# Will this change to a Trainium2 kernel pass its check?

The kernel runs 3 model parts in a row (tinystar, lstm, stablelm) on the 8 cores of one Trainium2 chip. It is written with Tile and Bass and kept as a source tree under src/, which a build step joins into one file. The check builds it, runs it in the instruction-level simulator with the race detector on, and compares the outputs with a reference. The source before the change passes.

## The change

~~~diff
--- a/src/common/exchange.py
+++ b/src/common/exchange.py
@@ -2,18 +2,21 @@
 from concourse.libnrt import ArmIdentity, PhysicalAddress, logical_to_physical_core_id
 from concourse.replica_groups import get_dma_mask_from_physical
 from src.common.types import CORES, GROUP
-def route_to_first(arm):
-    rank = arm.logical % CORES
-    phys = logical_to_physical_core_id(arm.logical - rank, arm.node_id_4)
-    first = PhysicalAddress.from_phys(phys, arm.node_id_4)
-    return rank, first.pnc, first.rid, get_dma_mask_from_physical(arm.pa.phys, first.phys)
+def route(arm, to):
+    phys = logical_to_physical_core_id(arm.logical - arm.logical % CORES + to, arm.node_id_4)
+    target = PhysicalAddress.from_phys(phys, arm.node_id_4)
+    return target.pnc, target.rid, get_dma_mask_from_physical(arm.pa.phys, target.phys)
 def arriving_on_first():
     sums = {}
     for k in range(128):
-        rank, _, _, mask = route_to_first(arm := ArmIdentity(k, n=128))
-        sums.setdefault(arm.logical - rank, []).append(bin(mask).count("1"))
+        _, _, mask = route(arm := ArmIdentity(k, n=128), 0)
+        sums.setdefault(arm.logical - arm.logical % CORES, []).append(bin(mask).count("1"))
     (total,) = {sum(counts) for counts in sums.values()}
     return total
+def arriving_from_partner():
+    arms = [ArmIdentity(k, n=128) for k in range(128)]
+    (count,) = {bin(route(arm, arm.logical % CORES ^ 1)[2]).count("1") for arm in arms}
+    return count
 class Exchange:
     def __init__(self, core, outs=(), firsts=(), stream=None):
         self.core, self.outs, self.firsts, self.left = core, list(outs), list(firsts), len(outs) + len(firsts)
@@ -38,16 +41,34 @@
     def send_to_first(self, parts):
         cc = self.collective
         for arm in self.core.tc.SwitchCoreId([mybir.EngineType.Pool], n=128):
-            rank, pid, routing_id, mask = route_to_first(arm)
-            route = dict(pid=pid, routing_id=routing_id, dma_engine_mask=mask)
+            rank = arm.logical % CORES
+            pid, routing_id, mask = route(arm, 0)
             for n, mine in parts.items():
                 recv, local = cc.sems[2 * (len(self.outs) + n) : 2 * (len(self.outs) + n) + 2]
-                cc.remote_dma(self.firsts[n][1](rank), mine, remote_sem=recv, local_sem=local, **route)
+                at = dict(pid=pid, routing_id=routing_id, dma_engine_mask=mask)
+                cc.remote_dma(self.firsts[n][1](rank), mine, remote_sem=recv, local_sem=local, **at)
                 cc.wait_inc(local, bin(mask).count("1"), acquire_for_writing=[mine])
                 if rank == 0:
                     cc.wait_inc(recv, arriving_on_first(), acquire=[self.firsts[n][0]])
         for _ in parts:
             self._sent()
+class PairExchange:
+    def __init__(self, core, outs):
+        self.core, self.outs, self.left = core, list(outs), len(outs)
+        self.manager = core.tc.collective(replica_groups=GROUP, shared_outs=self.outs, sems=2 * self.left, stream="first", alternate_barrier_sems=True)
+        self.collective = self.manager.__enter__()
+    def send(self, mine, part):
+        cc = self.collective
+        recv, local = cc.sems[2 * part : 2 * part + 2]
+        for arm in self.core.tc.SwitchCoreId([mybir.EngineType.Pool], n=128):
+            pid, routing_id, mask = route(arm, arm.logical % CORES ^ 1)
+            cc.remote_dma(self.outs[part], mine, remote_sem=recv, local_sem=local, pid=pid, routing_id=routing_id, dma_engine_mask=mask)
+        sent = cc.wait_inc(local, arriving_from_partner(), acquire_for_writing=[mine])
+        arrived = cc.wait_inc(recv, arriving_from_partner(), acquire=[self.outs[part]])
+        self.left -= 1
+        if not self.left:
+            self.manager.__exit__(None, None, None)
+        return sent, arrived
 def store_on_first(core, engine, out, source):
     engine.dma_start(out=out, in_=source, cond=core.pid < 1)
 
--- a/src/common/plan.py
+++ b/src/common/plan.py
@@ -24,8 +24,9 @@
     *lstm.FIXED,
     *stablelm.FIXED,
 ])
-KEYS = lay(RING, [("ring", SLOT * SLOTS)])
+KEYS = lay(RING, [("ring", SLOT * (SLOTS + 1))])
 WORK = lay(KEYS, [("keys", 65536)])
+lay(RING + SLOT * SLOTS, tinystar.IN_RING, KEYS)
 lay(WORK, tinystar.WORK)
 lay(WORK, lstm.WORK + stablelm.WORK)
 GAP = RING + stablelm.GAP
--- a/src/common/ring.py
+++ b/src/common/ring.py
@@ -1,3 +1,3 @@
 SLOT = 9216
-SLOTS = 8
+SLOTS = 7
 
--- a/src/late.py
+++ b/src/late.py
@@ -1,7 +1,7 @@
 from src.stablelm.layer import Attention
 from src.tinystar import handover
 LATE = """
-    d0 r0 d1 k2  r1 p0 d2 k1  s r2 d3 k1 b1 b1  r3 b3 b1 b1 k2 b1 o d4 p2 r4 k4 d5 p3 r5 k4 b1  b1 p4 b1 b1
+    d0 r0 d1 k2  r1 p0 d2 k1  s r2 d3 k1 b1 b1  r3 b3 b1 b1 k2 b1 o d4 p2 r4 k4 d5 p3 r5 k3 b1  b1 p4 b1 b1
     b1 d6 m6 y b2 p5  d7 r7 p6 v c b1 p7
 """
 def late_layers(core, lstm, keys, angles, y0, outs):
--- a/src/loads.py
+++ b/src/loads.py
@@ -12,13 +12,16 @@
     kv1, q1, o1, up1, down1 = tinystar.loads(ins, 1)
     return [
         kv0, q0,
-        Gate("kv0"), o0, *up0, *down0[:2], kv1, *down0[2:], q1, *keys[:2],
-        Gate("kv1+"), o1, *up1, *down1, w_in, w_back, keys[2],
-        Gate("xt"), lstm_o, *keys[3:5], sq,
+        Gate("kv0"), o0, *up0, *down0,
+        Gate("h0"), kv1, q1, o1,
+        Gate("sums0"), up1[0],
+        Gate("kv1"), up1[1], *down1, w_in, w_back, keys[0],
+        Gate("h1"), *keys[1:4],
+        Gate("xt"), lstm_o, *keys[4:6], sq,
         Gate("state0"), sk,
-        Gate("state1"), keys[5],
-        Gate("state2"), sv, *keys[6:8],
-        Gate("state3"), *keys[8:12],
+        Gate("state1"), keys[6],
+        Gate("state2"), sv, *keys[7:9],
+        Gate("state3"), *keys[9:12],
         Gate("state4"), *keys[12:], *values[0:2],
         Gate("state5"), so, *values[2:],
     ]
--- a/src/lstm/plan.py
+++ b/src/lstm/plan.py
@@ -6,6 +6,6 @@
     ("y1_mine", 2048),
     ("y1", 4096),
 ]
-WEIGHTS = {"w_in": 36864, "w_back": 45056, "lstm_o": 53248}
+WEIGHTS = {"w_in": 46080, "w_back": 54272, "lstm_o": 62464}
 BANKS = {"gates": (0, 1, 3), "rows": (3, 1, 1)}
 
--- a/src/main.py
+++ b/src/main.py
@@ -3,6 +3,9 @@
 def input_shard_spec():
     columns = (None, ALL)
     return {
+        "tinystar_w_up": (None, None, "hbm"),
+        "tinystar_b_up": (None, "hbm"),
+        "tinystar_w_down": (None, "hbm", None),
         "lstm_w_o": columns,
         "lstm_b_o": (ALL,),
         "stablelm_w_q": columns,
--- a/src/schedule.py
+++ b/src/schedule.py
@@ -41,6 +41,8 @@
                 first.append(lstm_weights.turn_gate_biases(core, "up"))
             elif norm == "a1":
                 core.stable_gains.turn("total")
+            elif norm == "m1":
+                keys.turn_groups(1, "SS")
         x, lstm_input = tinystar.run(core, x, load_rest, idle)
         y0 = handover.round_output(core, x)
         lstm_input.send_first(y0)
--- a/src/stablelm/plan.py
+++ b/src/stablelm/plan.py
@@ -10,8 +10,8 @@
     ("spread_max", 512),
 ]
 SHARED = {"weight_sums": "smix_all", "y2_mine": "v_new", "smix": "spread_max"}
-WEIGHTS = {"sk": 0, "sv": 8192, "so": 55296, "sq": 63488}
-GAP, GAP_BYTES = 16384, 20480
+WEIGHTS = {"sk": 0, "sv": 8192, "so": 16384, "sq": 64512}
+GAP, GAP_BYTES = 24576, 20480
 EARLY = [
     ("sxn", 2048),
     ("sh", 4096),
--- a/src/tinystar/config.py
+++ b/src/tinystar/config.py
@@ -4,7 +4,7 @@
 KT = WIDTH // 128
 HEADS, HEAD = 12, 64
 PAIRS = HEADS // 2
-HIDDEN = 3072
+HIDDEN = 3072 // 2
 EPS = 1e-5
 SCALE = 0.125
 PHASES, PHASE_TOKENS = 4, 32
--- a/src/tinystar/ffn.py
+++ b/src/tinystar/ffn.py
@@ -1,52 +1,52 @@
+from src.common.exchange import PairExchange
 from src.common.matmul import accumulate
-from src.common.pipe import pipe
 from src.common.types import ACT, ALU, BF16, F32, P
 from src.tinystar.config import HIDDEN, KT, TOKENS, WIDTH
 from src.tinystar.output import HALVES
+from src.tinystar.weights import CHUNKS
 BLOCKS = HIDDEN // P
 PER_BANK = 3
-BANKS = 4
-def up(core, body, i, h, weights, hid, banks, group):
-    nc, bank = core.nc, banks[group % BANKS]
-    body.wait("tensor", "scalar", PER_BANK * (group + 1 - BANKS))
-    for n in range(PER_BANK):
-        j = PER_BANK * group + n
-        columns = weights[j // KT][:].rearrange("p k (q j) -> p k j q", j=KT)[:, :, j % KT, :]
-        last = accumulate(nc, bank[:, n, :], [(columns[:, k, :], h[:, k, :]) for k in range(KT)])
-    body.wait("scalar", "tensor", body.step("tensor", last))
-    for n in range(PER_BANK):
-        j = PER_BANK * group + n
-        bias = core.gains.at("b_up", HIDDEN // WIDTH * i + j // KT, j % KT)
-        body.step("scalar", nc.scalar.activation(hid[:, j, :], bank[:, n, :], ACT.Gelu_apprx_tanh, bias=bias))
-def down(core, body, i, weights, hid, bank, x, lo, hi, first):
+def open_exchange(core, i):
+    h = core.arena.tile("h_in", [P, KT, TOKENS], BF16, name=f"h_in{i}")
+    sums = core.arena.tile("partial_in", [P, WIDTH], F32, name=f"partial_in{i}")
+    return PairExchange(core, [h[:], sums[:]]), h, sums
+def up(core, i, h, weights, hid, role):
     nc = core.nc
-    for k in range(BLOCKS):
-        if first and k % PER_BANK == 0:
-            body.wait("tensor", "scalar", k + PER_BANK)
-        last = nc.tensor.matmul(bank[:], hid[:, k, :], weights[k // KT][:, k % KT, lo:hi], start=k == 0, stop=False)
-        if not first and k % KT == KT - 1:
-            body.step("tensor", last)
-            body.finished("tensor", weights[k // KT])
-    ones, bias = core.consts.ones[0:1, 0:TOKENS], core.rows.at("b_down", WIDTH * i + lo, hi - lo)
-    last = nc.tensor.matmul(bank[:], ones, bias, start=False, stop=True)
-    body.wait("vector", "tensor", body.step("tensor", last))
-    body.step("vector", nc.vector.tensor_tensor(x[:, lo:hi], x[:, lo:hi], bank[:], ALU.add))
-def feed_forward(core, i, x, h):
-    arena = core.arena
-    hid = arena.tile("hid", [P, BLOCKS, TOKENS], BF16, name=f"hid{i}")
-    ups = [core.stream.get(f"up{i}{j}", ahead=0) for j in range(HIDDEN // WIDTH)]
-    downs = [core.stream.get(f"down{i}{j}", ahead=0) for j in range(HIDDEN // WIDTH)]
-    banks = [arena.bank("up", [P, PER_BANK, TOKENS], F32, turn=n, name=f"up{i}_bank{n}") for n in range(BANKS)]
-    sums = [arena.bank("queries", [P, WIDTH // 2], F32, turn=n, name=f"down{i}_bank{n}") for n in range(2)]
-    with pipe(core, f"ffn{i}") as body:
-        for group in range(BLOCKS // PER_BANK):
-            up(core, body, i, h, ups, hid, banks, group)
-            if group % 2:
-                body.finished("tensor", ups[group // 2])
-        for n, (lo, hi) in enumerate(HALVES):
-            down(core, body, i, downs, hid, sums[n], x, lo, hi, n == 0)
-        body.finished("tensor", h, hid, core.consts.ones, core.rows.tile)
-        body.finished("scalar", core.gains.tile, *banks)
-        body.finished("vector", x, *sums)
+    for group in range(BLOCKS // PER_BANK):
+        bank = core.arena.bank(role, [P, PER_BANK, TOKENS], F32, turn=group, name=f"{role}{i}_bank{group}")
+        blocks = range(PER_BANK * group, PER_BANK * (group + 1))
+        for j in blocks:
+            columns = weights[j // KT][:].rearrange("p k (q j) -> p k j q", j=KT)[:, :, j % KT, :]
+            accumulate(nc, bank[:, j % PER_BANK, :], [(columns[:, k, :], h[:, k, :]) for k in range(KT)])
+        for j in blocks:
+            bias = core.gains.at("b_up", CHUNKS * i + j // KT, j % KT)
+            nc.scalar.activation(hid[:, j, :], bank[:, j % PER_BANK, :], ACT.Gelu_apprx_tanh, bias=bias)
+def down(core, i, weights, hid, role, half, bias=False):
+    lo, hi = HALVES[half]
+    bank = core.arena.bank(role, [P, WIDTH // 2], F32, turn=half, name=f"{role}{i}_bank{half}")
+    pairs = [(hid[:, k, :], weights[k // KT][:, k % KT, lo:hi]) for k in range(BLOCKS)]
+    if bias:
+        pairs.insert(0, (core.consts.ones[0:1, 0:TOKENS], core.rows.at("b_down", WIDTH * i + lo, hi - lo)))
+    accumulate(core.nc, bank[:], pairs)
+    return bank
+def feed_forward(core, i, x, h, exchange, h_in, sums_in):
+    arena, nc = core.arena, core.nc
+    core.stream.open(f"h{i}", exchange.send(h[:], 0))
+    own, other = (arena.tile("hid", [P, BLOCKS, TOKENS], BF16, at=3072 * n, name=f"hid{i}{n}") for n in range(2))
+    ups = [core.stream.get(f"up{i}{j}", ahead=0) for j in range(CHUNKS)]
+    downs = [core.stream.get(f"down{i}{j}", ahead=0) for j in range(CHUNKS)]
     core.stream.run_ahead(4)
+    up(core, i, h, ups, own, "up")
+    up(core, i, h_in, ups, other, "up_in")
+    partial = arena.tile("partial", [P, WIDTH], F32, name=f"partial{i}")
+    for half, copy in enumerate((nc.vector.tensor_copy, nc.scalar.copy)):
+        lo, hi = HALVES[half]
+        copy(partial[:, lo:hi], down(core, i, downs, other, "down_in", half)[:])
+    core.stream.open(f"sums{i}", exchange.send(partial[:], 1))
+    banks = [down(core, i, downs, own, "down", half, bias=True) for half in range(2)]
+    core.stream.run_ahead(4)
+    for half, (lo, hi) in enumerate(HALVES):
+        nc.vector.tensor_tensor(x[:, lo:hi], x[:, lo:hi], banks[half][:], ALU.add)
+        if half == 0:
+            nc.vector.tensor_tensor(x[:], x[:], sums_in[:], ALU.add)
 
--- a/src/tinystar/layer.py
+++ b/src/tinystar/layer.py
@@ -5,7 +5,7 @@
 from src.tinystar.config import HEAD, HEADS, LAYERS, TOKENS, WIDTH
 from src.tinystar.handover import Input
 from src.tinystar.project import keys_and_values, normed, queries
-from src.tinystar.ffn import feed_forward
+from src.tinystar.ffn import feed_forward, open_exchange
 from src.tinystar.output import attention_output
 def load_tokens(core, ins):
     raw = core.arena.tile("x_first", [P, WIDTH], BF16, name="x_first")
@@ -35,21 +35,22 @@
             core.nc.scalar.copy(x[:], raw[:])
             qt, kt = padded(core)
         keys_and_values(core, i, h, every, exchange)
+        exchange, h_in, sums_in = open_exchange(core, i)
         core.warm(3, "turn_keys")
         queries(core, i, h, qt)
         attention = Attention(core, i, qt, kt)
         if i == 0:
             core.consts.cast("step", "spread", "split")
-            core.stream.start("up01")
+            core.stream.start("up00")
             load_rest()
         attention.take(every)
         mix = attention.run()
         attention_output(core, i, x, mix)
+        idle(f"m{i}")
+        h = normed(core, x, i, "g_m", "b_m", f"m{i}")
+        feed_forward(core, i, x, h, exchange, h_in, sums_in)
         if i == LAYERS - 1:
             lstm_input = Input(core)
-        idle(f"m{i}")
-        h = normed(core, x, i, "g_m", "b_m", f"m{i}")
-        feed_forward(core, i, x, h)
         idle(f"a{i + 1}")
     return x, lstm_input
 
--- a/src/tinystar/plan.py
+++ b/src/tinystar/plan.py
@@ -13,6 +13,7 @@
     ("rows", 9728),
     ("wkv", 1536),
 ]
+IN_RING = [("h_in", 1536), ("partial", 3072), ("partial_in", 3072)]
 SHARED = {"const_raw": "hid", "kv": "mixed", "x_first": "mix", "gains_rows": "x", "y0t": "hid"}
 BANKS = {
     "wide": (0, 2, 2),
@@ -21,5 +22,8 @@
     "narrow": (4, 1, 3),
     "total": (7, 1, 1),
     "up": (4, 1, 4),
+    "up_in": (0, 1, 4),
+    "down_in": (4, 1, 2),
+    "down": (6, 1, 2),
 }
 
~~~

## Review

The diff keeps KEYS where it was, eight slots past RING, and lays tinystar.IN_RING at RING + SLOT * SLOTS, where ring slot 7 used to be. This look at src/common/plan.py asks how lay places tiles, what base RING has, and which other tiles are placed relative to RING.

~~~text
$ cat -n src/common/plan.py | sed -n '1,70p'
1	from src.common.ring import SLOT, SLOTS
2	from src.lstm import plan as lstm
3	from src.stablelm import plan as stablelm
4	from src.tinystar import plan as tinystar
5	SBUF_BYTES = 192 * 1024
6	BANK_BYTES = 2048
7	SPOTS = {}
8	BANKS = tinystar.BANKS | lstm.BANKS | stablelm.BANKS
9	def lay(first, table, limit=SBUF_BYTES):
10	    for name, size in table:
11	        assert name not in SPOTS and first % 32 == 0, name
12	        SPOTS[name] = (first, size)
13	        first += size
14	    assert first <= limit, f"{table[-1][0]} ends at {first}, {first - limit} bytes too far"
15	    return first
16	RING = lay(0, [
17	    ("fixed", 32),
18	    ("consts", 2688),
19	    ("gains", 384),
20	    ("stable_gains", 128),
21	    ("angles", 32),
22	    ("rows_late", 2560),
23	    ("small", 1024),
24	    *lstm.FIXED,
25	    *stablelm.FIXED,
26	])
27	KEYS = lay(RING, [("ring", SLOT * SLOTS)])
28	WORK = lay(KEYS, [("keys", 65536)])
29	lay(WORK, tinystar.WORK)
30	lay(WORK, lstm.WORK + stablelm.WORK)
31	GAP = RING + stablelm.GAP
32	lay(GAP, stablelm.EARLY, GAP + stablelm.GAP_BYTES)
33	lay(GAP, stablelm.LATE, GAP + stablelm.GAP_BYTES)
34	for table in (tinystar.SHARED, stablelm.SHARED):
35	    for spot, owner in table.items():
36	        SPOTS[spot] = SPOTS[owner]
~~~

The page showed RING placed after the fixed tiles and a ring of SLOT * SLOTS bytes. By the diff that length stays eight times SLOT and IN_RING lies inside the eighth slot, so bytes there depend on who else uses ring offsets. This grep asks which lines read SLOTS, WEIGHTS, Gate, open, start and run_ahead.

~~~text
$ grep -rnE 'SLOTS?\b|WEIGHTS|Gate|\.open\(|\.start\(|run_ahead|turn_groups|SPOTS|GAP' src
src/tinystar/handover.py:29:        self.core.stream.open("xt", self.send(0, self.exchange, 0))
src/tinystar/layer.py:43:            core.stream.start("up01")
src/tinystar/project.py:29:    core.stream.open(f"kv{i}", exchange.send(mine[:], "R (j m) f -> S (R m) j f", sizes={"m": 16}))
src/tinystar/ffn.py:51:    core.stream.run_ahead(4)
src/schedule.py:22:        core.stream.start("q0")
src/schedule.py:49:        keys.turn_groups(2)
src/common/arena.py:1:from src.common.plan import BANKS, BANK_BYTES, SPOTS
src/common/arena.py:9:        first, size = SPOTS[spot]
src/common/stream.py:2:from src.common.ring import SLOT, SLOTS
src/common/stream.py:10:class Gate:
src/common/stream.py:23:    def run_ahead(self, count):
src/common/stream.py:25:            if self.next == len(self.items) or (isinstance(self.items[self.next], Gate) and self.items[self.next].name not in self.marks):
src/common/stream.py:29:        self.start(name)
src/common/stream.py:30:        self.run_ahead(ahead)
src/common/stream.py:35:        if isinstance(item, Gate):
src/common/stream.py:39:            spot, at = "ring", self.slot % SLOTS * SLOT
src/common/plan.py:1:from src.common.ring import SLOT, SLOTS
src/common/plan.py:7:SPOTS = {}
src/common/plan.py:11:        assert name not in SPOTS and first % 32 == 0, name
src/common/plan.py:12:        SPOTS[name] = (first, size)
src/common/plan.py:27:KEYS = lay(RING, [("ring", SLOT * SLOTS)])
src/common/plan.py:31:GAP = RING + stablelm.GAP
src/common/plan.py:32:lay(GAP, stablelm.EARLY, GAP + stablelm.GAP_BYTES)
src/common/plan.py:33:lay(GAP, stablelm.LATE, GAP + stablelm.GAP_BYTES)
src/common/plan.py:36:        SPOTS[spot] = SPOTS[owner]
src/common/ring.py:1:SLOT = 9216
src/common/ring.py:2:SLOTS = 8
src/lstm/step.py:4:class Gates:
src/lstm/step.py:46:        self.core.stream.open(f"state{self.t}", self.exchange.send(mine[:], "R p f -> S p R f", part=self.part))
src/lstm/output.py:28:    core.stream.open("rows", exchange.send(flat, "R (c j) f -> S (j c) R f", sizes={"c": 8}))
src/lstm/layer.py:5:from src.lstm.step import Gates, NextState
src/lstm/layer.py:18:        self.gates[t] = Gates(self.core, t)
src/lstm/layer.py:25:            self.core.stream.open(f"state{t}", self.input.send(ahead, following.exchange, 1))
src/lstm/layer.py:37:            self.core.stream.run_ahead(20)
src/lstm/plan.py:9:WEIGHTS = {"w_in": 36864, "w_back": 45056, "lstm_o": 53248}
src/lstm/weights.py:5:from src.lstm.plan import WEIGHTS
src/lstm/weights.py:12:        Load("w_in", [P, KT, 4, P], gate_blocks(ins["lstm_w_in"], pid), "ring", WEIGHTS["w_in"]),
src/lstm/weights.py:13:        Load("w_back", [P, KT, 4, P], gate_blocks(ins["lstm_w_back"], pid), "ring", WEIGHTS["w_back"]),
src/lstm/weights.py:14:        Load("lstm_o", [P, KT, P], [(whole, ins["lstm_w_o"][:, :].rearrange("(k p) n -> p k n", p=P))], "ring", WEIGHTS["lstm_o"]),
src/late.py:25:            keys.turn_groups(int(value), "SS" if attention else "VS")
(57 lines in all)
~~~

The list, cut at 40 of 57 lines, showed that src/common/stream.py lines 10 to 39 hold the gate and that line 39 takes slot modulo SLOTS. This look at that file asks how slot numbers, gates and waits for loads are set, and what happens when a gate is never opened before its load.

~~~text
$ cat -n src/common/stream.py | sed -n '1,60p'
1	from src.common.order import wait_for
2	from src.common.ring import SLOT, SLOTS
3	from src.common.types import BF16
4	SEMAPHORES = 12
5	IN_FLIGHT = 4
6	RUN = 4608
7	class Load:
8	    def __init__(self, name, shape, parts, spot=None, at=0, run=RUN):
9	        self.name, self.shape, self.parts, self.spot, self.at, self.run = name, shape, parts, spot, at, run
10	class Gate:
11	    def __init__(self, name):
12	        self.name = name
13	class Stream:
14	    def __init__(self, core, items):
15	        self.core, self.items, self.next, self.slot, self.count = core, list(items), 0, 0, 0
16	        self.landed = [core.tc.alloc_semaphore(f"landed{i}") for i in range(SEMAPHORES)]
17	        self.tiles, self.marks, self.gate, self.sections = {}, {}, None, []
18	    def open(self, name, marks):
19	        self.marks[name], self.marks[name + "+"] = marks
20	    def start(self, name):
21	        while name not in self.tiles:
22	            self._step()
23	    def run_ahead(self, count):
24	        for _ in range(count):
25	            if self.next == len(self.items) or (isinstance(self.items[self.next], Gate) and self.items[self.next].name not in self.marks):
26	                return
27	            self._step()
28	    def get(self, name, ahead=4):
29	        self.start(name)
30	        self.run_ahead(ahead)
31	        return self.tiles[name]
32	    def _step(self):
33	        item, core = self.items[self.next], self.core
34	        self.next += 1
35	        if isinstance(item, Gate):
36	            self.gate = self.marks[item.name]
37	            return
38	        if item.spot is None:
39	            spot, at = "ring", self.slot % SLOTS * SLOT
40	            self.slot += 1
41	        else:
42	            spot, at = item.spot, item.at
43	        tile = core.arena.tile(spot, item.shape, BF16, at=at, name=f"w_{item.name}")
44	        landed = self.landed[self.count % SEMAPHORES]
45	        self.count += 1
46	        done = {(landed, 16 * len(item.parts)): [tile[:]]}
47	        with core.tc.tile_critical(name=f"load_{item.name}", done=done) as section:
48	            for pick, source in item.parts:
49	                core.nc.sync.dma_start(out=pick(tile), in_=source, max_dma_last_dim=item.run).then_inc(landed, 16)
50	        if self.gate is not None:
51	            wait_for(core.tc, section, self.gate.ins.name, "bulk loads wait for the exchange")
52	        self.sections.append(section)
53	        if len(self.sections) > IN_FLIGHT:
54	            wait_for(core.tc, section, self.sections[-1 - IN_FLIGHT].name, "an exchange queues behind loads in flight")
55	        self.tiles[item.name] = tile
56	def whole(tile):
57	    return tile[:]
~~~

The loads that the stream places are built from Load calls. This grep asks for each Load line, its explicit ring place, and the HIDDEN and CHUNKS names that decide how many chunks are loaded.

~~~text
$ grep -rnE 'Load\(|HIDDEN|CHUNKS|WEIGHTS|GAP|b_up|b_down' src
src/tinystar/config.py:7:HIDDEN = 3072
src/tinystar/weights.py:3:from src.tinystar.config import HEAD, HIDDEN, KT, WIDTH
src/tinystar/weights.py:4:CHUNKS = HIDDEN // WIDTH
src/tinystar/weights.py:9:    kv = Load(f"kv{i}", [P, KT, 2 * HEAD], [
src/tinystar/weights.py:13:    q = Load(f"q{i}", [P, KT, WIDTH], [(whole, spread(w["q"]))])
src/tinystar/weights.py:14:    o = Load(f"o{i}", [P, KT, WIDTH], [(whole, w["o"].rearrange("(k p) n -> p k n", p=P))])
src/tinystar/weights.py:16:    for j in range(CHUNKS):
src/tinystar/weights.py:18:        ups.append(Load(f"up{i}{j}", [P, KT, WIDTH], [(whole, spread(w["up"][:, cut]))]))
src/tinystar/weights.py:19:        downs.append(Load(f"down{i}{j}", [P, KT, WIDTH], [(whole, spread(w["down"][cut, :]))]))
src/tinystar/weights.py:22:    up = ins["tinystar_b_up"][:, :].rearrange("l (u n) -> (l u) n", u=CHUNKS)
src/tinystar/weights.py:23:    return [(k, ins[f"tinystar_{k}"][:, :]) for k in ("g_a", "b_a", "g_m", "b_m")] + [("b_up", up)]
src/tinystar/weights.py:26:    return [(k, flat(k)) for k in ("b_k", "b_v", "b_q", "b_o", "b_down")]
src/tinystar/ffn.py:4:from src.tinystar.config import HIDDEN, KT, TOKENS, WIDTH
src/tinystar/ffn.py:6:BLOCKS = HIDDEN // P
src/tinystar/ffn.py:19:        bias = core.gains.at("b_up", HIDDEN // WIDTH * i + j // KT, j % KT)
src/tinystar/ffn.py:30:    ones, bias = core.consts.ones[0:1, 0:TOKENS], core.rows.at("b_down", WIDTH * i + lo, hi - lo)
src/tinystar/ffn.py:37:    ups = [core.stream.get(f"up{i}{j}", ahead=0) for j in range(HIDDEN // WIDTH)]
src/tinystar/ffn.py:38:    downs = [core.stream.get(f"down{i}{j}", ahead=0) for j in range(HIDDEN // WIDTH)]
src/common/plan.py:31:GAP = RING + stablelm.GAP
src/common/plan.py:32:lay(GAP, stablelm.EARLY, GAP + stablelm.GAP_BYTES)
src/common/plan.py:33:lay(GAP, stablelm.LATE, GAP + stablelm.GAP_BYTES)
src/lstm/plan.py:9:WEIGHTS = {"w_in": 36864, "w_back": 45056, "lstm_o": 53248}
src/lstm/weights.py:5:from src.lstm.plan import WEIGHTS
src/lstm/weights.py:12:        Load("w_in", [P, KT, 4, P], gate_blocks(ins["lstm_w_in"], pid), "ring", WEIGHTS["w_in"]),
src/lstm/weights.py:13:        Load("w_back", [P, KT, 4, P], gate_blocks(ins["lstm_w_back"], pid), "ring", WEIGHTS["w_back"]),
src/lstm/weights.py:14:        Load("lstm_o", [P, KT, P], [(whole, ins["lstm_w_o"][:, :].rearrange("(k p) n -> p k n", p=P))], "ring", WEIGHTS["lstm_o"]),
src/stablelm/plan.py:13:WEIGHTS = {"sk": 0, "sv": 8192, "so": 55296, "sq": 63488}
src/stablelm/plan.py:14:GAP, GAP_BYTES = 16384, 20480
src/stablelm/plan.py:37:        return "ring", WEIGHTS["sq"] + 4096 * (group - 2)
src/stablelm/weights.py:4:from src.stablelm.plan import WEIGHTS
src/stablelm/weights.py:8:    out = [Load(f"s{k}", [P, KT, MINE], halves(k), "ring", WEIGHTS[f"s{k}"], run=512) for k in ("q", "k", "v")]
src/stablelm/weights.py:10:    return out + [Load("so", [P, KT, MINE], [(whole, o)], "ring", WEIGHTS["so"])]
src/stablelm/cache.py:11:    return Load(f"keys{g}", [P, GROUP_SEQS, 2, P], [(flat, group(ins["stablelm_k_past"], g))], "keys", 4096 * g)
src/stablelm/cache.py:13:    return Load(f"values{g}", [P, GROUP_SEQS, 2, P], [(flat, group(ins["stablelm_v_past"], g))], *values_spot(g))
~~~

The stream.py page showed slots taken as slot modulo SLOTS and a gate meeting marks at line 36; this list showed line 37 of src/stablelm/plan.py also laying on sq. The diff's PairExchange builds on src/common/exchange.py, so this look asks how collectives enter, which streams and barrier semaphores they name, and what wait_inc acquires.

~~~text
$ cat -n src/common/exchange.py | sed -n '1,60p'
1	from concourse import mybir
2	from concourse.libnrt import ArmIdentity, PhysicalAddress, logical_to_physical_core_id
3	from concourse.replica_groups import get_dma_mask_from_physical
4	from src.common.types import CORES, GROUP
5	def route_to_first(arm):
6	    rank = arm.logical % CORES
7	    phys = logical_to_physical_core_id(arm.logical - rank, arm.node_id_4)
8	    first = PhysicalAddress.from_phys(phys, arm.node_id_4)
9	    return rank, first.pnc, first.rid, get_dma_mask_from_physical(arm.pa.phys, first.phys)
10	def arriving_on_first():
11	    sums = {}
12	    for k in range(128):
13	        rank, _, _, mask = route_to_first(arm := ArmIdentity(k, n=128))
14	        sums.setdefault(arm.logical - rank, []).append(bin(mask).count("1"))
15	    (total,) = {sum(counts) for counts in sums.values()}
16	    return total
17	class Exchange:
18	    def __init__(self, core, outs=(), firsts=(), stream=None):
19	        self.core, self.outs, self.firsts, self.left = core, list(outs), list(firsts), len(outs) + len(firsts)
20	        self.local_inc = core.nc.gpsimd.remote_dma_broadcast_local_sem_inc
21	        ties = {} if outs else dict(alternate_barrier_sems=True)
22	        shared = [*self.outs, *(out for out, _ in self.firsts)]
23	        stream = stream if outs else "first"
24	        self.manager = core.tc.collective(replica_groups=GROUP, shared_outs=shared, sems=2 * self.left, stream=stream, **ties)
25	        self.collective = self.manager.__enter__()
26	    def _sent(self):
27	        self.left -= 1
28	        if not self.left:
29	            self.manager.__exit__(None, None, None)
30	    def send(self, mine, pattern, sizes=None, part=0):
31	        cc, out = self.collective, self.outs[part]
32	        recv, local = cc.sems[2 * part : 2 * part + 2]
33	        inc = cc.remote_dma_broadcast_einops(out, mine, remote_sem=recv, repeat=pattern, sizes=sizes, local_sem=local)
34	        sent = cc.wait_inc(local, self.local_inc, acquire_for_writing=[mine])
35	        arrived = cc.wait_inc(recv, inc, acquire=[out])
36	        self._sent()
37	        return sent, arrived
38	    def send_to_first(self, parts):
39	        cc = self.collective
40	        for arm in self.core.tc.SwitchCoreId([mybir.EngineType.Pool], n=128):
41	            rank, pid, routing_id, mask = route_to_first(arm)
42	            route = dict(pid=pid, routing_id=routing_id, dma_engine_mask=mask)
43	            for n, mine in parts.items():
44	                recv, local = cc.sems[2 * (len(self.outs) + n) : 2 * (len(self.outs) + n) + 2]
45	                cc.remote_dma(self.firsts[n][1](rank), mine, remote_sem=recv, local_sem=local, **route)
46	                cc.wait_inc(local, bin(mask).count("1"), acquire_for_writing=[mine])
47	                if rank == 0:
48	                    cc.wait_inc(recv, arriving_on_first(), acquire=[self.firsts[n][0]])
49	        for _ in parts:
50	            self._sent()
51	def store_on_first(core, engine, out, source):
52	    engine.dma_start(out=out, in_=source, cond=core.pid < 1)
~~~

The page showed that Exchange ties barrier semaphores with alternate_barrier_sems only for collectives on stream first, which PairExchange also takes, and that waits acquire the shared outs. This grep asks where the library defines that option, its streams and its per-collective semaphores.

~~~text
$ grep -rnE 'alternate_barrier_sems|def collective|class .*Collective|def wait_inc|def remote_dma|barrier_sem|shared_outs' lib/concourse
(library or docs, not printed)
~~~

That list, cut at 40 of 142 lines, pointed to tile.py lines 603 to 671 for the rule on shared barrier semaphores. Open from the diff: bytes of so, sq, GAP and values_spot. This look at src/stablelm/plan.py asks which tiles lie in GAP and where each values group is placed.

~~~text
$ cat -n src/stablelm/plan.py | sed -n '1,70p'
1	FIXED = [("stable_gains_rows", 2048)]
2	WORK = [
3	    ("y0", 1536),
4	    ("values", 8192),
5	    ("sx", 2048),
6	    ("query_blocks", 2048),
7	    ("v_new", 512),
8	    ("scores", 2048),
9	    ("top", 256),
10	    ("spread_max", 512),
11	]
12	SHARED = {"weight_sums": "smix_all", "y2_mine": "v_new", "smix": "spread_max"}
13	WEIGHTS = {"sk": 0, "sv": 8192, "so": 55296, "sq": 63488}
14	GAP, GAP_BYTES = 16384, 20480
15	EARLY = [
16	    ("sxn", 2048),
17	    ("sh", 4096),
18	    ("qk", 1024),
19	    ("turning", 1024),
20	    ("product", 1024),
21	    ("angles_cast", 64),
22	]
23	LATE = [
24	    ("shifted", 2048),
25	    ("weight_blocks", 4096),
26	    ("new_diagonal", 1024),
27	    ("srec", 2048),
28	    ("smix_half", 2048),
29	    ("smix_all", 4096),
30	    ("y2", 4096),
31	]
32	BANKS = {"late": (5, 1, 2), "qk": (7, 1, 1), "odd": (4, 1, 1)}
33	def values_spot(group):
34	    if group < 2:
35	        return "values", 4096 * group
36	    if group < 4:
37	        return "ring", WEIGHTS["sq"] + 4096 * (group - 2)
38	    return ("ring", 4096 * (group - 4)) if group < 8 else ("keys", 4096 * (group - 8))
~~~

The page showed the tables EARLY and LATE, which src/common/plan.py lays in GAP, values 2 and 3 on sq, and values 4 to 7 on ring bytes 0 to 16383. With the diff's offsets, so at 16384 ends where GAP at 24576 starts. This grep asks which calls take each load and its run-ahead, who opens each Exchange, and where GAP tiles and gains are allocated.

~~~text
$ grep -rnE 'stream\.get\(|Exchange\(|Input\(|"(sxn|sh|qk|turning|product|angles_cast|shifted|weight_blocks|new_diagonal|srec|gains|gains_rows|keys)"|"hbm"|def turn_groups|idle\(' src
src/main.py:2:ALL = ("core_a", "core_b", "hbm")
src/tinystar/handover.py:17:        self.exchange = Exchange(core, [self.out(0)])
src/tinystar/handover.py:43:    Exchange(core, firsts=[(rows[:, :], lambda rank: slots[rank])]).send_to_first({0: y0[:]})
src/tinystar/output.py:6:    w, nc = core.stream.get(f"o{i}"), core.nc
src/tinystar/layer.py:31:        exchange = Exchange(core, [every[:]])
src/tinystar/layer.py:49:            lstm_input = Input(core)
src/tinystar/layer.py:50:        idle(f"m{i}")
src/tinystar/layer.py:53:        idle(f"a{i + 1}")
src/tinystar/project.py:21:    w = core.stream.get(f"kv{i}")
src/tinystar/project.py:32:    w = core.stream.get(f"q{i}")
src/tinystar/plan.py:16:SHARED = {"const_raw": "hid", "kv": "mixed", "x_first": "mix", "gains_rows": "x", "y0t": "hid"}
src/tinystar/ffn.py:37:    ups = [core.stream.get(f"up{i}{j}", ahead=0) for j in range(HIDDEN // WIDTH)]
src/tinystar/ffn.py:38:    downs = [core.stream.get(f"down{i}{j}", ahead=0) for j in range(HIDDEN // WIDTH)]
src/schedule.py:25:        core.gains = Columns(core, "gains", 6, tinystar_weights.column_vectors(ins), core.nc.scalar)
src/schedule.py:38:        def idle(norm):
src/common/plan.py:19:    ("gains", 384),
src/common/plan.py:28:WORK = lay(KEYS, [("keys", 65536)])
src/lstm/step.py:42:            self.exchange = Exchange(core, [self.tile[:], *more], firsts, "state")
src/lstm/output.py:25:    exchange = Exchange(core, [rows[:].rearrange("s r t u -> s r (t u)")], stream="rows")
src/lstm/layer.py:12:        self.w_in, self.w_back, self.w_o = stream.get("w_in"), stream.get("w_back"), stream.get("lstm_o")
src/stablelm/mix.py:10:    rec = arena.tile("srec", [HEAD, HEADS, SEQS], F32, name="srec")
src/stablelm/mix.py:20:    values = {g: core.stream.get(f"values{g}", ahead=0) for g in groups}
src/stablelm/output.py:14:    w, bank = core.stream.get("so"), core.arena.bank("late", [P, MINE], F32, name="y2_bank")
src/stablelm/layer.py:30:    qk = arena.tile("qk", [P, 2, HEADS, HEAD], BF16, name="qk")
src/stablelm/layer.py:31:    bank = arena.bank("qk", [P, 2, MINE], F32, name="sqk_bank")
src/stablelm/project.py:12:    xn = core.arena.tile("sxn", [P, UNIQUE], BF16, name="sxn")
src/stablelm/project.py:17:    h = arena.tile("sh", [P, 2, BLOCKS, SEQS], BF16, name="sh")
src/stablelm/project.py:33:    w = core.stream.get(f"s{name}", ahead=1)
src/stablelm/project.py:44:    a, b, c, d = (arena.tile("turning", shape, F32, at=128 * i, name=f"{name}_turning{i}") for i in range(4))
src/stablelm/project.py:53:    product = arena.tile("product", [P, HEADS, HEAD], F32, name="product")
src/stablelm/project.py:64:    bank = core.arena.bank("qk", [P, 2, SEQS], BF16, name="sq_bank")
src/stablelm/plan.py:16:    ("sxn", 2048),
src/stablelm/plan.py:17:    ("sh", 4096),
src/stablelm/plan.py:18:    ("qk", 1024),
src/stablelm/plan.py:19:    ("turning", 1024),
src/stablelm/plan.py:20:    ("product", 1024),
src/stablelm/plan.py:21:    ("angles_cast", 64),
src/stablelm/plan.py:24:    ("shifted", 2048),
src/stablelm/plan.py:25:    ("weight_blocks", 4096),
src/stablelm/plan.py:26:    ("new_diagonal", 1024),
(50 lines in all)
~~~

The list, cut at 40 of 50 lines, showed get with default run-ahead for kv, q and o and none for ffn weights, but no allocation of angles_cast. Since the diff edits src/schedule.py, this look asks when angles, idle turns, keys turns and the late layers run.

~~~text
$ cat -n src/schedule.py | sed -n '14,70p'
14	from src.tinystar import layer as tinystar
15	from src.tinystar import weights as tinystar_weights
16	def run(tc, ins, outs):
17	    with ExitStack() as stack:
18	        core = Core(stack, tc)
19	        stack.enter_context(tc.manual_schedule())
20	        x = tinystar.load_tokens(core, ins)
21	        core.stream = Stream(core, bulk(core, ins))
22	        core.stream.start("q0")
23	        core.load_consts()
24	        core.consts.load("eye")
25	        core.gains = Columns(core, "gains", 6, tinystar_weights.column_vectors(ins), core.nc.scalar)
26	        core.consts.cast("eye")
27	        core.rows = Rows(core, "rows", tinystar_weights.row_vectors(ins), core.nc.scalar)
28	        core.consts.load("step", "spread", "split")
29	        late, first = [], []
30	        def load_rest():
31	            core.stable_gains = Columns(core, "stable_gains", 8, stablelm_weights.column_vectors(ins), core.nc.gpsimd)
32	            rows = lstm_weights.row_vectors(ins, core.pid) + stablelm_weights.row_vectors(ins)
33	            core.rows_late = Rows(core, "rows_late", rows, core.nc.gpsimd)
34	            late.extend([
35	                lstm_state.load_state(core, ins), lstm_weights.load_output_bias(core, ins), stablelm_weights.load_angles(core, ins)
36	            ])
37	        keys = Keys(core, "turn_keys")
38	        def idle(norm):
39	            if norm == "m0":
40	                first.extend(lstm_state.turn_state(core, *late[0], keys.role, "narrow"))
41	                first.append(lstm_weights.turn_gate_biases(core, "up"))
42	            elif norm == "a1":
43	                core.stable_gains.turn("total")
44	        x, lstm_input = tinystar.run(core, x, load_rest, idle)
45	        y0 = handover.round_output(core, x)
46	        lstm_input.send_first(y0)
47	        keys.role = "late"
48	        core.nc.scalar.preload_act_table(ACT.Exp)
49	        keys.turn_groups(2)
50	        core.warm(6, "rows")
51	        late_layers(core, Lstm(core, *first, late[1], lstm_input), keys, late[2], y0, outs)
~~~

The page showed manual_schedule at line 19, stable gains turned at a1, and keys.turn_groups(2) after the handover; no line allocated angles_cast. One more group is turned at m1, so the first k4 of late.py reaches keys12 behind Gate state4. This look at src/lstm/layer.py asks where the state gates are opened.

~~~text
$ cat -n src/lstm/layer.py | sed -n '1,60p'
1	from src.common.exchange import store_on_first
2	from src.common.types import BF16, P
3	from src.lstm.config import KT, SEQS, STEPS
4	from src.lstm.output import EARLY, OwnInputs, project_rows, rows_on_first, share_rows, store_early_rows
5	from src.lstm.step import Gates, NextState
6	from src.lstm.weights import merge_repeated_inputs
7	class Lstm:
8	    def __init__(self, core, state, cell, gate_bias, output_bias, lstm_input):
9	        self.core, self.input, self.cell, self.gate_bias, self.output_bias = core, lstm_input, cell, gate_bias, output_bias
10	        self.states = {0: state}
11	        stream = core.stream
12	        self.w_in, self.w_back, self.w_o = stream.get("w_in"), stream.get("w_back"), stream.get("lstm_o")
13	        merge_repeated_inputs(core, self.w_in)
14	        self.own = OwnInputs(core, lstm_input)
15	        self.rows = core.arena.tile("y1_mine", [SEQS, STEPS, P], BF16, name="y1_mine")
16	        self.gates, self.early, self.sent, self.last = {}, None, [], None
17	    def drive(self, t):
18	        self.gates[t] = Gates(self.core, t)
19	        self.gates[t].drive(self.input, self.w_in)
20	    def step(self, t):
21	        ahead = t + 1 if t + 2 < STEPS else 0
22	        following = NextState(self.core, t, [self.input.out(ahead)] if ahead else [], exchange=self.last)
23	        self._step(t, following)
24	        if ahead:
25	            self.core.stream.open(f"state{t}", self.input.send(ahead, following.exchange, 1))
26	    def step_with_last_exchange(self, t, outs, firsts):
27	        last = self.core.arena.tile("xt", [P, KT, SEQS], BF16, name="last_state")
28	        following = NextState(self.core, t, [*outs, last[:]], firsts)
29	        self._step(t, following)
30	        self.last = last, following.exchange
31	        return following.exchange
32	    def _step(self, t, following):
33	        self.gates[t].recur(self.states[t], self.w_back)
34	        self.cell, mine = self.gates[t].close(self.cell, self.gate_bias)
35	        self.states[t + 1] = following.share(mine)
36	        if t > 4:
37	            self.core.stream.run_ahead(20)
38	    def project(self, t):
39	        part, place = self.input.part_of(t)
40	        if place == 0:
41	            self.own.order(part)
42	        project_rows(self.core, t, self.own.tile, self.states[t + 1], self.w_o, self.output_bias, self.rows[:, t, :])
43	    def share(self):
44	        self.early = share_rows(self.core, self.rows[:, 0:EARLY, :], lambda: self.project(EARLY - 1))
45	    def open_rows(self, first, stop):
46	        rows, slots = rows_on_first(self.core, first, stop)
47	        self.sent.append((first, stop, rows))
48	        return slots
49	    def store(self, out):
50	        first, stop, rows = self.sent.pop(0)
51	        store_on_first(self.core, self.core.nc.sync, out[SEQS * first : SEQS * stop, :], rows[:, :])
52	    def store_early(self, out):
53	        store_early_rows(self.core, self.early, out)
~~~

Line 25 showed a state gate opened inside step; step.py line 46 opened one too, so Gate state4 likely precedes k4. Still open from the diff: other users of the ring bytes, when angles_cast is allocated, the wkv place, and the banks behind turn_keys. This grep asks for those lines.

~~~text
$ grep -rnE '"ring"|angles_cast|turn_keys|"wkv"|GROUP =|def (tile|bank|turn_groups|load_angles|step)\(|stream\.get\(f"keys|"(narrow|total|rows)": |op == |letter|\.step\(t|"k"|"r"|\("sxn"|"shifted"' src
src/tinystar/layer.py:38:        core.warm(3, "turn_keys")
src/tinystar/plan.py:14:    ("wkv", 1536),
src/tinystar/plan.py:20:    "turn_keys": (2, 1, 2),
src/tinystar/plan.py:21:    "narrow": (4, 1, 3),
src/tinystar/plan.py:22:    "total": (7, 1, 1),
src/tinystar/weights.py:8:    w = {k: ins[f"tinystar_w_{k}"][i] for k in ("q", "k", "v", "o", "up", "down")}
src/tinystar/weights.py:10:        (lambda t: t[:, :, 0:HEAD], spread(w["k"])),
src/tinystar/weights.py:12:    ], spot="wkv")
src/tinystar/attend.py:12:    def bank(self, role, shape, dtype, name):
src/schedule.py:37:        keys = Keys(core, "turn_keys")
src/common/transpose.py:11:    core.warm(3, "turn_keys")
src/common/arena.py:8:    def tile(self, spot, shape, dtype, at=0, name=None):
src/common/arena.py:14:    def bank(self, role, shape, dtype, turn=0, name=None):
src/common/pipe.py:6:    def step(self, engine, instruction):
src/common/stream.py:39:            spot, at = "ring", self.slot % SLOTS * SLOT
src/common/plan.py:27:KEYS = lay(RING, [("ring", SLOT * SLOTS)])
src/common/types.py:9:GROUP = [list(range(CORES))]
src/lstm/layer.py:20:    def step(self, t):
src/lstm/plan.py:10:BANKS = {"gates": (0, 1, 3), "rows": (3, 1, 1)}
src/lstm/weights.py:12:        Load("w_in", [P, KT, 4, P], gate_blocks(ins["lstm_w_in"], pid), "ring", WEIGHTS["w_in"]),
src/lstm/weights.py:13:        Load("w_back", [P, KT, 4, P], gate_blocks(ins["lstm_w_back"], pid), "ring", WEIGHTS["w_back"]),
src/lstm/weights.py:14:        Load("lstm_o", [P, KT, P], [(whole, ins["lstm_w_o"][:, :].rearrange("(k p) n -> p k n", p=P))], "ring", WEIGHTS["lstm_o"]),
src/late.py:13:        elif kind == "r":
src/late.py:24:        elif kind == "k":
src/stablelm/layer.py:32:    for i, name in enumerate(("q", "k")):
src/stablelm/project.py:12:    xn = core.arena.tile("sxn", [P, UNIQUE], BF16, name="sxn")
src/stablelm/plan.py:16:    ("sxn", 2048),
src/stablelm/plan.py:21:    ("angles_cast", 64),
src/stablelm/plan.py:24:    ("shifted", 2048),
src/stablelm/plan.py:37:        return "ring", WEIGHTS["sq"] + 4096 * (group - 2)
src/stablelm/plan.py:38:    return ("ring", 4096 * (group - 4)) if group < 8 else ("keys", 4096 * (group - 8))
src/stablelm/weights.py:8:    out = [Load(f"s{k}", [P, KT, MINE], halves(k), "ring", WEIGHTS[f"s{k}"], run=512) for k in ("q", "k", "v")]
src/stablelm/weights.py:10:    return out + [Load("so", [P, KT, MINE], [(whole, o)], "ring", WEIGHTS["so"])]
src/stablelm/weights.py:14:    return [(f"s_b_{k}", ins[f"stablelm_b_{k}"][:].unsqueeze(0)) for k in ("q", "k", "v")]
src/stablelm/weights.py:15:def load_angles(core, ins):
src/stablelm/weights.py:21:    out = core.arena.tile("angles_cast", [P, 2, ROTARY], F32, name="angles")
src/stablelm/cache.py:19:        tile = core.stream.get(f"keys{g}", ahead=1)
src/stablelm/cache.py:28:    def turn_groups(self, n, engines="VS"):
src/stablelm/softmax.py:34:    shifted = arena.tile("shifted", [P, SEQS, 4], F32, name="shifted")
~~~

Line 21 of src/stablelm/weights.py makes angles_cast, though the lines did not show in which function; cache.py line 19 takes keys with run-ahead one, turn_keys is banks 2 and 3, and wkv is explicit. An earlier list pointed to lib/concourse/tile.py line 603: which wait placement does it allow PairExchange?

~~~text
$ cat -n lib/concourse/tile.py | sed -n '603,682p'
(library or docs, not printed)
~~~

The page asks that the wait_inc on a send's local_sem slot stand in the arm that issued the send, whereas PairExchange waits after the arms. No line showed that this breaks a count. The remaining question for the check is whether placement, gates and pair counts hold.

## Verdict

1. The change halves HIDDEN per core, exchanges h and partial sums between pairs, and gives the eighth ring slot to IN_RING.
2. Memory: IN_RING takes 64512 to 72192 of the ring (1536 + 3072 + 3072). Only sq and values 2 and 3 are seen to return there; sq follows Gate xt, opened after the feed-forward. The tile so ends at 24576 where GAP starts, GAP ends at 45056, and w_in starts at 46080.
3. Overwrites: by stream.py lines 23 to 41, q1 takes slot 6. w_in and w_back are taken at o1's run-ahead, likely after down01 and q1 were read. Slots 1 to 4 take up1 and down1 after o0, up00, up01 and down00.
4. Gates: keys0 precedes the m1 turn; h1 opens before keys1. The first k4 needs state4, which r4 likely opens in step (lstm/layer.py lines 20 to 25).
5. Semaphores: each part has its own two slots.
6. Open: arena.py, the function that allocates angles_cast, equal DMA mask counts for pairs, hbm as the lowest rank bit, and waits placed outside the arms. The last weighs most, but equal counts in every arm likely make it harmless. The kernel likely passes.

Forecast: passes.

## The check

~~~text
tile_stack_tinystar_lstm_stablelm.py: 44 modules, 1549 lines
Relative error of output 0 in the simulator: 4.515e-03
Relative error of output 1 in the simulator: 4.834e-03
Relative error of output 2 in the simulator: 5.906e-03
1 passed
~~~

## What the pass rests on

The check passed with three relative errors below 6e-03, which does not show why. The new w_in offset is what keeps w_in off down11, whose slot is taken before w_in and read after it. This look at src/common/arena.py asks how a tile is placed.

~~~text
$ cat -n src/common/arena.py | sed -n '1,40p'
1	from src.common.plan import BANKS, BANK_BYTES, SPOTS
2	class Arena:
3	    def __init__(self, stack, tc):
4	        self.tc = tc
5	        self.sbuf = stack.enter_context(tc.sbuf_pool(name="arena", bufs=1))
6	        self.psum = stack.enter_context(tc.psum_pool(name="banks", bufs=1))
7	        self.count = 0
8	    def tile(self, spot, shape, dtype, at=0, name=None):
9	        first, size = SPOTS[spot]
10	        need = _free_bytes(shape, dtype)
11	        assert at + need <= size, f"{spot}: {at} + {need} bytes do not fit in {size}"
12	        self.count += 1
13	        return self.sbuf.tile(shape, dtype, name=name or f"{spot}_{self.count}", offset=first + at)
14	    def bank(self, role, shape, dtype, turn=0, name=None):
15	        first, width, slots = BANKS[role]
16	        assert _free_bytes(shape, dtype) <= width * BANK_BYTES, f"{role}: {shape} does not fit in {width} banks"
17	        self.count += 1
18	        bank = first + width * (turn % slots)
19	        return self.psum.tile(shape, dtype, name=name or f"{role}_{self.count}", offset=bank * BANK_BYTES)
20	def _free_bytes(shape, dtype):
21	    size = 4 if "32" in str(dtype) else 2
22	    for n in shape[1:]:
23	        size *= n
24	    return size
~~~

The arena page showed that a tile is placed by an explicit offset in one pool, so the library decides what happens to an overlapped tile. This grep asks where the library states when an overlapped tile is released and whether a new tile waits for accesses traced after it.

~~~text
$ grep -rnE 'overlap.*(tile|release|slot)|(tile|release|slot).*overlap|released? (when|after|once|by)|last (use|access|reader)|auto.?release' lib/concourse/tile.py
(nothing)
~~~

No line of tile.py matched those words, so the rule on overlapped tiles is still open. This grep over the docs asks where pages describe the release of a tile, explicit offsets and waiting for a slot.

~~~text
$ grep -rnE 'offset=|releas|overlap.*tile|tile slot|deadlock' docs
(library or docs, not printed)
~~~

The list pointed to docs/trainium-docs/programming-models/02-tile.md, whose line 48 says that tiles placed with offset= may overlap and that Tile adds the waits. This look there asks what becomes of a tile that is read after a later tile has been written on its bytes, and whether the wait reaches reads traced later.

~~~text
$ cat -n docs/trainium-docs/programming-models/02-tile.md | sed -n '46,66p'
(library or docs, not printed)
~~~

For tiles placed with offset=, the page answered that the first write of a tile is held until every tile written earlier on the same bytes has been used for the last time, so an overlap with down11 should stall rather than corrupt. This look at src/stablelm/cache.py asks whether the keys turn at m1 puts keys0 on an engine that down11's readers follow.

~~~text
$ cat -n src/stablelm/cache.py | sed -n '9,45p'
9	    return tile[:].rearrange("p b a n -> p b (a n)")
10	def key_load(ins, g):
11	    return Load(f"keys{g}", [P, GROUP_SEQS, 2, P], [(flat, group(ins["stablelm_k_past"], g))], "keys", 4096 * g)
12	def value_load(ins, g):
13	    return Load(f"values{g}", [P, GROUP_SEQS, 2, P], [(flat, group(ins["stablelm_v_past"], g))], *values_spot(g))
14	class Keys:
15	    def __init__(self, core, role):
16	        self.core, self.tiles, self.role = core, [], role
17	    def turn(self, engines="VS"):
18	        core, nc, g = self.core, self.core.nc, len(self.tiles)
19	        tile = core.stream.get(f"keys{g}", ahead=1)
20	        self.tiles.append(tile)
21	        for half in range(2):
22	            bank = core.arena.bank(self.role, [P, 4, 2, P], BF16, turn=half, name=f"keys_bank{g}{half}")
23	            for b in range(4):
24	                for a in range(2):
25	                    nc.tensor.transpose(bank[:, b, a, :], tile[:, 4 * half + b, a, :], core.consts.eye[:])
26	            copy = nc.vector.tensor_copy if engines[half] == "V" else nc.scalar.copy
27	            copy(tile[:, 4 * half : 4 * half + 4, :, :], bank[:])
28	    def turn_groups(self, n, engines="VS"):
29	        for _ in range(n):
30	            self.turn(engines)
~~~

The lines answered that turn_groups transposes keys0 on the tensor engine (cache.py lines 21 to 25), and by the diff schedule.py's m1 branch runs before the feed-forward that reads down11. The remaining question for this run is whether a w_in that overlaps the last 1024 bytes of down11 closes a cycle through keys0.

The offset 46080 starts w_in where down11's slot ends (36864 + 9216). At 45056, where GAP ends, w_in covers down11's last 1024 bytes. Its load then waits for down11's last use, the down matmuls of the layer 1 feed-forward. keys0 is loaded behind w_in on the sync queue, and the keys turn at m1 puts transposes of keys0 ahead of those matmuls on the tensor engine. Each then waits for the other, so Tile's scheduler should refuse the build.

~~~diff
--- a/src/lstm/plan.py
+++ b/src/lstm/plan.py
@@ -6,6 +6,6 @@
     ("y1_mine", 2048),
     ("y1", 4096),
 ]
-WEIGHTS = {"w_in": 46080, "w_back": 54272, "lstm_o": 62464}
+WEIGHTS = {"w_in": 45056, "w_back": 54272, "lstm_o": 62464}
 BANKS = {"gates": (0, 1, 3), "rows": (3, 1, 1)}
 
~~~

A deadlock at the build is likely: the load of w_in waits for down11's release, while the tensor engine waits for keys0, which is queued behind w_in.

~~~text
tile_stack_tinystar_lstm_stablelm.py: 44 modules, 1549 lines
E   concourse.bass_interp.DeadlockException: Deadlock detected!
E   Tile w_w_in_1674 (needed by I-5583, InstRemoteWaitInc from src/common/stream.py:47) is waiting for a slot of tag 'offset=60768 bytes=8192 bufs=1 align_bytes=32' of pool 'arena' (bufs=1); live tiles on the bytes of that tag's free slots: w_down11_1331.
E   If tiles on the same bytes must be live at the same time, give one of them other bytes, for example with offset= or a larger ring window.
Core 0 deadlocked waiting for tile slot w_w_in_1674 (space=SB, bytes=1048576, tag=Some("offset=60768 bytes=8192 bufs=1 align_bytes=32_arena_95")) in I-5583
(cores stuck: [0]; every core's waits and its program are in check.log)
1 failed
~~~

## Why

With w_in at ring offset 46080, where down11's slot ends (36864 + 9216), the check passes. In the one try, src/lstm/plan.py put w_in at 45056, over down11's last 1024 bytes, and Tile's scheduler refused the build: w_w_in was waiting for its slot while w_down11 was live on those bytes. A cycle likely runs through keys0, whose load follows w_in in src/loads.py and whose transposes at m1 precede down11's matmuls on the tensor engine; the printed message does not name keys0, so that link is not isolated. Nor do the runs isolate the IN_RING tiles, the gates or PairExchange's waits. To carry away: in these runs, with keys0 loaded behind w_in and transposed ahead of down11's matmuls, the build held with w_in clear of down11's bytes and failed with w_in over the last 1024 of them.

Read before the verdict: src/common/plan.py:1-70, src/common/stream.py:1-60, src/common/exchange.py:1-60, src/stablelm/plan.py:1-70, src/schedule.py:14-70, src/lstm/layer.py:1-60, lib/concourse/tile.py:603-682.
